# Will this change to a Trainium2 kernel pass its check?

The kernel runs 3 model parts in a row (gemma1b, dsv2, olmo1) on the 8 cores of one Trainium2 chip. It is written with Tile and Bass and kept as a source tree under src/, which a build step joins into one file. The check builds it, runs it in the instruction-level simulator with the race detector on, and compares the outputs with a reference. The source before the change passes.

## The change

~~~diff
--- a/src/common/stream.py
+++ b/src/common/stream.py
@@ -1,36 +1,35 @@
 class Stream:
-    DEPTH = 8
+    DEPTH, WINDOW, PIECE = 8, 4, 2048
     def __init__(self, tc):
-        self.tc, self.turn = tc, 0
+        self.tc, self.turn, self.flow = tc, 0, 0
         self.sems = [tc.alloc_semaphore(f"stream{i}") for i in range(self.DEPTH)]
+        self.flows = [tc.alloc_semaphore(f"flow{i}") for i in range(self.WINDOW)]
         self.left, self.ticks, self.need = tc.alloc_semaphore("left"), 0, 0
-    def sent(self, lanes, pause=()):
-        with lanes.section("sent", list(pause[:1])) as s:
+    def sent(self, lanes):
+        with lanes.section("sent", []) as s:
             s.pool.up(self.tc.nc.gpsimd.nop())
-            for t in pause:
-                self.tc.nc.gpsimd.wait_ge(s.pool.sem, s.pool.n)
-                s.pool.up(self.tc.nc.gpsimd.memset(t[:], 0.0))
             self.tc.nc.gpsimd.nop().then_inc(self.left, 1)
         self.ticks += 1
     def gate(self):
         self.need = self.ticks
-    def batch(self, *loads, queue=None):
-        queue = queue or self.tc.nc.sync
-        sem = self.sems[self.turn % self.DEPTH]
-        loads = list(loads)
+    def _issue(self, name, sem, queue, loads):
         tensors = list({id(load[0]): load[0] for load in loads}.values())
-        with self.tc.tile_critical(name=f"load{self.turn}", done={(sem, 16 * len(loads)): [t[:] for t in tensors]}):
+        with self.tc.tile_critical(name=name, done={(sem, 16 * len(loads)): [t[:] for t in tensors]}):
             if self.need:
                 queue.wait_ge(self.left, self.need)
                 self.need = 0
             for tensor, source, *dst in loads:
                 queue.dma_start(dst[0] if dst else tensor[:], source).then_inc(sem, 16)
+    def batch(self, *loads, queue=None):
+        self._issue(f"load{self.turn}", self.sems[self.turn % self.DEPTH], queue or self.tc.nc.sync, list(loads))
         self.turn += 1
     def run(self, batches):
         for loads in batches:
-            self.batch(*loads)
-def pieces(tensor, source, cuts, dst=None):
-    dst = tensor[:] if dst is None else dst
-    edges = [0, *cuts, source.shape[1]]
-    return [(tensor, source[:, a:z, :], dst[:, a:z, :]) for a, z in zip(edges, edges[1:])]
+            for tensor, source, *dst in loads:
+                dst = dst[0] if dst else tensor[:]
+                step = source.shape[1] if len(source.shape) < 3 else max(1, self.PIECE // (2 * source.shape[2]))
+                for at in range(0, source.shape[1], step):
+                    piece = slice(at, min(at + step, source.shape[1]))
+                    self._issue(f"flow{self.flow}", self.flows[self.flow % self.WINDOW], self.tc.nc.sync, [(tensor, source[:, piece], dst[:, piece])])
+                    self.flow += 1
 
--- a/src/dsv2/layer.py
+++ b/src/dsv2/layer.py
@@ -1,12 +1,9 @@
 from src.common.consts import ACT, ALU, gain
-from src.common.stream import pieces
 from src.dsv2.config import GEMMA_TILES as G, TILES
 def rows(env, name):
     return env.ins["dsv2_" + name].rearrange("(k p) n -> p k n", p=128)
 def attention_loads(env, m):
-    loads = {name: (w, rows(env, name)) for w, name in ((m.wkv, "w_kv"), (m.wq, "w_q"), (m.lift, "w_lift"))}
-    loads["w_o"] = pieces(m.wo, rows(env, "w_o"), (1,))
-    return loads
+    return {name: (w, rows(env, name)) for w, name in ((m.wkv, "w_kv"), (m.wq, "w_q"), (m.lift, "w_lift"), (m.wo, "w_o"))}
 def _fold(nc, s, m, c, w, k, freed, parts):
     g = lambda k: gain(c, "dsv2_g_a")[:, k : k + 1]
     if k + G < TILES:
--- a/src/schedule.py
+++ b/src/schedule.py
@@ -66,46 +66,36 @@
         r.gather(0, g.kvo[:])
         stream.sent(env.lanes)
         stream.gate()
-        lifts = g_layer.lift_loads(env, g)
-        stream.run(([wo], [lifts[0]], [lifts[1]]))
+        stream.run(([wo], *([load] for load in g_layer.lift_loads(env, g))))
         setup.fill_queries(nc, env.lanes, env.arena, env.c, t)
         setup.mask(nc, env.lanes, env.c, t)
         g_queries.run(env, g)
+        more, lowers = d_layer.attention_loads(env, d), g_layer.lower_loads(env, g)
+        stream.run(([more["w_kv"]], *lowers, [more["w_q"]]))
         g_entry.residual(env, g)
         g_scores.run(env, g)
         setup.load_rest(nc, env.ins, env.c, t)
         g_mix.run(env, g)
         r.scatter(1, g.yhead0[:])
         r.scatter(2, g.yhead1[:])
-        stream.sent(env.lanes)
-        stream.gate()
-        stream.batch(lifts[2])
+        d_ffn.prepare(env, d.gate0, d.gate1, d.up0, d.up1)
+        stream.run(([more["w_lift"]], [more["w_o"]], *([load] for load in d_layer.lift_loads(env, d))))
         g_attn_out.run(env, g)
         r.gather(3, g.h20[:])
         r.gather(4, g.h21[:])
-        stream.sent(env.lanes, [g.pause])
         r.gather(5, g.h2c[:])
         setup.fill_rest(nc, env.lanes, env.arena, env.c, t)
 def gemma_ffn(env, g, d):
-    stream = env.stream
-    stream.gate()
-    down0, down1 = g_layer.lower_loads(env, g)
-    more = d_layer.attention_loads(env, d)
-    stream.run(([more["w_kv"]], down0, down1, [more["w_q"]], [more["w_lift"]], more["w_o"]))
-    d_ffn.prepare(env, d.gate0, d.gate1, d.up0)
     d_keys.prepare(env, d)
     keys = d_layer.fold_kv(env, d, lambda i: range(3 * i - 12, 3 * i - 9) if i >= 4 else ())
     queries = d_layer.fold_q(env, d, lambda i: (i - 2,) if 2 <= i < 8 else range(6, 9) if i == 8 else ())
     g_ffn.first(env, g, keys, queries)
 def dsv2_attention(env, d, g, o):
     nc, tc, stream = env.nc, env.tc, env.stream
-    lifts = d_layer.lift_loads(env, d)
+    more = o_layer.loads(env, o)
     with Round(tc, [g.sumsa0[:], g.sumsa1[:], d.yall0[:], d.yall1[:], d.latall[:]]) as r:
         r.scatter(0, g.parta0[:])
         r.scatter(1, g.parta1[:])
-        stream.sent(env.lanes)
-        stream.gate()
-        stream.batch(lifts[0])
         g_ffn.lift_piece(env, g, 0, 4)
         nc.scalar.preload_act_table_set(LOG_EXP)
         g_fold.run(env, g, False, d.y0a)
@@ -113,25 +103,23 @@
         r.gather(3, d.y0a[:, FOLDED:, :])
         d_latent.run(env, d)
         r.gather(4, d.lat[:])
-        stream.sent(env.lanes, [g.pause])
-        stream.gate()
-        stream.run([load] for load in lifts[1:3])
         nc.scalar.preload_act_table_set(GELU)
         g_ffn.lift_piece(env, g, 4, 7, banks=(3, 4, 6))
-        d_ffn.prepare(env, d.up1)
         d_ffn.prepare_lower(env, d)
-        stream.batch(lifts[3])
+        stream.run(d_layer.lower_loads(env, d))
         nc.scalar.preload_act_table_set(LOG_EXP)
         d_queries.squares(env, d)
         d_queries.products(env, d, 0)
         d_queries.products(env, d, 1)
+        stream.run([load] for load in more["k"])
         d_queries.turn(env, d)
         d_keys.rotary(env, d)
         d_keys.run(env, d)
     env.nc.gpsimd.tensor_copy(env.c.y0t[:, :, :OWN], d.y0a[:])
     d_scores.run(env, d)
+    stream.run((more["qkv"][:1], more["qkv"][2:]))
 def dsv2_out(env, d, g, o):
-    stream = env.stream
+    stream, more = env.stream, o_layer.loads(env, o)
     with Round(env.tc, [d.sumsx[:], d.sums0[:], d.sums1[:], d.hall2a[:], d.hall2b0[:], d.hall2b1[:], g.sumsb[:]]) as r:
         d_mix.start(env, d)
         r.scatter(0, d.partx[:])
@@ -139,23 +127,19 @@
         r.scatter(1, d.part0[:])
         d_mix.products(env, d, 1)
         r.scatter(2, d.part1[:])
+        stream.run((more["qkv"][1:2],))
         g_ffn.lower_piece(env, g, 0, 4)
         d_attn_out.run(env, d, False)
         r.gather(3, d.h2a[:])
         g_ffn.lower_piece(env, g, 4, 9)
         r.scatter(6, g.partb[:])
+        stream.run((more["v"],))
         d_attn_out.run(env, d, True)
         r.gather(4, d.h2b0[:])
         r.gather(5, d.h2b1[:])
-        stream.sent(env.lanes, [g.pause, g.pause, g.pause])
         env.nc.scalar.preload_act_table_set(SILU)
         d_ffn.lift(env, d)
 def dsv2_ffn(env, d, g, o):
-    stream = env.stream
-    stream.gate()
-    stream.run(d_layer.lower_loads(env, d))
-    more = o_layer.loads(env, o)
-    stream.run((more["k"][:2], more["k"][2:]))
     env.nc.scalar.preload_act_table_set(LOG_EXP)
     g_fold.start(env, g, True)
     d_ffn.pack_more(env, d)
@@ -170,13 +154,10 @@
     into = [d.sumsa[:], o.hall[:], o.mixall[:], d.sumsb0[:], d.sumsb1[:], o.res[:], y0[:], y1[0][:], y1[1][:], o.rows[:]]
     with Round(tc, into) as r:
         r.scatter(0, d.parta[:])
-        env.stream.sent(env.lanes)
-        env.stream.gate()
-        more = o_layer.loads(env, o)
-        env.stream.run((more["qkv"][:1], more["qkv"][1:]))
         g_output.own(env, g, y0)
         r.to_rank0(6, g.nat[:48, :], g_output.place(y0))
         d_ffn.lift_piece(env, d, 3, 6)
+        env.stream.run((o_layer.loads(env, o)["wo"],))
         nc.scalar.preload_act_table_set(LOG_EXP)
         d_fold.first(env, d)
         o_cache.run(env, o, 0)
@@ -185,9 +166,6 @@
         o_entry.finish(env, o)
         r.gather(1, o.h[:])
         r.scatter(5, d.y1t[:, :, 0:6].rearrange("p (s n) t -> p s n t", s=8))
-        env.stream.sent(env.lanes)
-        env.stream.gate()
-        env.stream.run((more["v"], more["wo"]))
         o_scores.prepare(env, o)
         o_cache.run(env, o, 2)
         o_cache.run(env, o, 3)
~~~

## Review

The diff moves many stream loads earlier and drops sent and gate pairs in src/schedule.py. What does the schedule look like before the change up to line 80, and which rounds, allocations and plans surround the loads there?

~~~text
$ cat -n src/schedule.py | sed -n '1,80p'
1	import src.dsv2.attn_out as d_attn_out
2	import src.dsv2.ffn as d_ffn
3	import src.dsv2.fold as d_fold
4	import src.dsv2.keys as d_keys
5	import src.dsv2.latent as d_latent
6	import src.dsv2.layer as d_layer
7	import src.dsv2.mix as d_mix
8	import src.dsv2.output as d_output
9	import src.dsv2.plan as d_plan
10	import src.dsv2.queries as d_queries
11	import src.dsv2.scores as d_scores
12	import src.gemma1b.attn_out as g_attn_out
13	import src.gemma1b.entry as g_entry
14	import src.gemma1b.ffn as g_ffn
15	import src.gemma1b.fold as g_fold
16	import src.gemma1b.keys as g_keys
17	import src.gemma1b.layer as g_layer
18	import src.gemma1b.mix as g_mix
19	import src.gemma1b.output as g_output
20	import src.gemma1b.plan as g_plan
21	import src.gemma1b.queries as g_queries
22	import src.gemma1b.scores as g_scores
23	import src.olmo1.cache as o_cache
24	import src.olmo1.entry as o_entry
25	import src.olmo1.layer as o_layer
26	import src.olmo1.mix as o_mix
27	import src.olmo1.output as o_output
28	import src.olmo1.plan as o_plan
29	import src.olmo1.scores as o_scores
30	import src.olmo1.token as o_token
31	from src.common import setup
32	from src.common.consts import GELU, LOG_EXP, SILU
33	from src.common.env import Env
34	from src.common.exchange import Round, on_rank0
35	from src.dsv2.config import FOLDED, OWN, SPLIT
36	def run(tc, ins, outs, stack):
37	    env = Env(tc, ins, stack)
38	    nc = env.nc
39	    g = env.arena.lay("gemma", g_plan.TABLE)
40	    d = env.arena.lay("dsv2", d_plan.TABLE)
41	    o = env.arena.lay("olmo", o_plan.TABLE)
42	    t = setup.place(nc, env.arena)
43	    with tc.manual_schedule():
44	        gemma_attention(env, g, d, t)
45	        gemma_ffn(env, g, d)
46	        dsv2_attention(env, d, g, o)
47	        dsv2_out(env, d, g, o)
48	        dsv2_ffn(env, d, g, o)
49	        tail(env, g, d, o, outs)
50	def gemma_attention(env, g, d, t):
51	    nc, tc, stream = env.nc, env.tc, env.stream
52	    wk0, wk1, wq, wv, wo = g_layer.attention_loads(env, g)
53	    nc.scalar.preload_act_table_set(LOG_EXP)
54	    pid = nc.sync.partition_id()
55	    norm, *gains = setup.first_gains(env.ins, t)
56	    for loads in ([norm], [wk0], [wk1], gains):
57	        stream.batch(*loads, queue=nc.scalar)
58	    rows = g_entry.own_rows(env.ins, g, pid), g_entry.query_rows(env.ins, g, pid)
59	    stream.run(([rows[0]], setup.own_angles(env.ins, t, pid), [wv], [rows[1]], [wq], setup.query_angles(env.ins, env.c, t, pid)))
60	    setup.identity(nc, env.lanes, env.c, t)
61	    with Round(tc, [g.kvall[:], g.ysums0[:], g.ysums1[:], g.hall0[:], g.hall1[:], g.hallc[:]]) as r:
62	        g_entry.own(env, g, t)
63	        setup.fill_gains(nc, env.lanes, env.arena, env.c, t)
64	        setup.fill_own(nc, env.lanes, env.arena, env.c, t)
65	        g_keys.run(env, g, t)
66	        r.gather(0, g.kvo[:])
67	        stream.sent(env.lanes)
68	        stream.gate()
69	        lifts = g_layer.lift_loads(env, g)
70	        stream.run(([wo], [lifts[0]], [lifts[1]]))
71	        setup.fill_queries(nc, env.lanes, env.arena, env.c, t)
72	        setup.mask(nc, env.lanes, env.c, t)
73	        g_queries.run(env, g)
74	        g_entry.residual(env, g)
75	        g_scores.run(env, g)
76	        setup.load_rest(nc, env.ins, env.c, t)
77	        g_mix.run(env, g)
78	        r.scatter(1, g.yhead0[:])
79	        r.scatter(2, g.yhead1[:])
80	        stream.sent(env.lanes)
~~~

The lines showed that the arena is laid out from g_plan.TABLE, d_plan.TABLE and o_plan.TABLE (src/schedule.py:39-41); the loads of lines 56-59 come before the round of line 61, those of line 70 inside it. Following the import of src.dsv2.plan at line 9: at which offsets do the dsv2 weights loaded early by the diff lie?

~~~text
$ cat -n src/dsv2/plan.py | sed -n '1,80p'
1	from src.common.arena import BF16, CONST, F32, WEIGHT as W, WORK as A
2	TABLE = {
3	    "wkv": (W + 69312, [128, 16, 576], BF16),
4	    "wq": (W + 87744, [128, 16, 384], BF16),
5	    "wqr": (W + 100032, [128, 9, 128], BF16),
6	    "lift": (W + 104128, [128, 4, 512], BF16),
7	    "wo": (W + 108224, [128, 2, 2048], BF16),
8	    "gate0": (W + 116480, [128, 5568], BF16),
9	    "gate1": (W + 127616, [128, 5568], BF16),
10	    "up0": (W, [128, 5568], BF16),
11	    "up1": (W + 11136, [128, 5568], BF16),
12	    "down0": (W + 22272, [128, 6, 1024], BF16),
13	    "down1": (W + 34560, [128, 6, 1024], BF16),
14	    "wkr": (A + 25152, [128, 9, 128], BF16),
15	    "wtmp": (A + 39712, [128, 2, 576], F32),
16	    "y0a": (CONST + 5536, [128, 9, 32], BF16),
17	    "yall0": (W + 138752, [128, 8, 5, 32], BF16),
18	    "yall1": (W + 141312, [128, 8, 4, 32], BF16),
19	    "sqall": (W + 143360, [128, 9, 256], BF16),
20	    "rsq": (A + 53952, [128, 2], F32),
21	    "xga": (A + 13280, [128, 16, 6], F32),
22	    "xgb": (A + 13664, [128, 16, 26], F32),
23	    "sq": (A + 15328, [128, 9, 32], BF16),
24	    "sqa": (A + 15328, [128, 16, 6], BF16),
25	    "sqb": (A + 15520, [128, 16, 26], BF16),
26	    "lv": (A + 13280, [128, 4, 256], BF16),
27	    "rs": (A + 17376, [128, 32], F32),
28	    "lat": (A + 17504, [128, 5, 32], BF16),
29	    "latg": (A + 17824, [128, 4, 32], F32),
30	    "lsq": (A + 18336, [128, 4, 32], BF16),
31	    "lrs": (A + 18592, [128, 32], F32),
32	    "mixa": (A + 18720, [128, 2, 48], BF16),
33	    "mixb": (A + 18912, [128, 2, 208], BF16),
34	    "latall": (A + 29920, [128, 8, 5, 32], BF16),
35	    "q": (A + 32480, [128, 3, 256], BF16),
36	    "kn": (A + 34016, [128, 2, 256], BF16),
37	    "kr": (A + 16352, [128, 2, 256], BF16),
38	    "v": (A + 36064, [128, 2, 256], BF16),
39	    "t": (A + 47008, [128, 2, 256], F32),
40	    "kt": (A + 20736, [128, 2, 256], F32),
41	    "sm": (W + 146944, [128, 4, 256], F32),
42	    "st": (A + 53888, [128, 16], F32),
43	    "p": (W + 138752, [128, 4, 256], BF16),
44	    "inv": (W + 140800, [128, 2, 256], F32),
45	    "pt": (W + 144896, [128, 2, 2, 256], BF16),
46	    "partx": (A + 37088, [128, 8, 16, 6], BF16),
47	    "part0": (A + 38624, [128, 8, 8, 26], BF16),
48	    "part1": (A + 41952, [128, 8, 8, 26], BF16),
49	    "sumsx": (A + 22848, [128, 8, 16, 6], BF16),
50	    "sums0": (A + 24384, [128, 8, 8, 26], BF16),
51	    "sums1": (A + 27712, [128, 8, 8, 26], BF16),
52	    "x1": (A + 32480, [128, 16, 32], F32),
53	    "h2a": (A + 16352, [128, 16, 6], BF16),
54	    "h2b0": (A + 16544, [128, 8, 26], BF16),
55	    "h2b1": (A + 16960, [128, 8, 26], BF16),
56	    "hall2a": (A + 3328, [128, 8, 16, 6], BF16),
57	    "hall2b0": (A + 4864, [128, 8, 8, 26], BF16),
58	    "hall2b1": (A + 8192, [128, 8, 8, 26], BF16),
59	    "ha": (A + 17504, [128, 16, 48], BF16),
60	    "hb0": (A + 37088, [128, 8, 208], BF16),
61	    "hb1": (A + 40416, [128, 8, 208], BF16),
62	    "act": (A + 34560, [128, 3, 208], F32),
63	    "hida": (A + 19744, [128, 6, 48], BF16),
64	    "hidb": (A, [128, 6, 208], BF16),
65	    "parta": (A + 23232, [128, 8, 16, 6], BF16),
66	    "sumsa": (A + 24768, [128, 8, 16, 6], BF16),
67	    "partb0": (A + 37920, [128, 8, 8, 26], BF16),
68	    "partb1": (A + 41248, [128, 8, 8, 26], BF16),
69	    "sumsb0": (A + 44576, [128, 8, 8, 26], BF16),
70	    "sumsb1": (A + 47904, [128, 8, 8, 26], BF16),
71	    "y1t": (A + 51232, [128, 16, 32], BF16),
72	    "nat0": (A + 23232, [128, 1024], BF16),
73	    "nat1": (A + 20736, [128, 1024], BF16),
74	}
~~~

The table puts wkv at W+69312, wq at W+87744, up0 at W, up1 at W+11136 and down0 at W+22272, while gate1 ends at W+138752 (127616 + 5568*2). Which gemma tiles of g_plan.TABLE, imported at src/schedule.py:20, share those bytes?

~~~text
$ cat -n src/gemma1b/plan.py | sed -n '1,80p'
1	from src.common.arena import BF16, CONST, F32, WEIGHT as W, WORK as A
2	TABLE = {
3	    "wk0": (W, [128, 4, 256], BF16),
4	    "wk1": (W + 2048, [128, 5, 256], BF16),
5	    "wv": (W + 4608, [128, 9, 256], BF16),
6	    "wq": (W + 9216, [128, 9, 256], BF16),
7	    "wo": (W + 13824, [128, 2, 1152], BF16),
8	    "gate": (W + 22080, [128, 9, 864], BF16),
9	    "up0": (W + 37632, [128, 4, 864], BF16),
10	    "up1": (W + 44544, [128, 5, 864], BF16),
11	    "down0": (W + 53184, [128, 7, 640], BF16),
12	    "down1": (W + 62144, [128, 7, 512], BF16),
13	    "xo": (A, [128, 1152], BF16),
14	    "xt": (A + 2304, [128, 9, 48], F32),
15	    "sq": (A + 4032, [128, 9, 48], BF16),
16	    "xg": (A + 4896, [128, 9, 48], F32),
17	    "rs": (A + 49600, [128, 48], F32),
18	    "kprod": (A + 6624, [128, 4, 48], F32),
19	    "ksq": (A + 7392, [128, 2, 48], BF16),
20	    "krs": (A + 7584, [128, 48], F32),
21	    "kvo": (A + 7776, [128, 4, 48], BF16),
22	    "kvall": (A + 8160, [128, 8, 4, 48], BF16),
23	    "xgo": (A + 11232, [128, 9, 48], BF16),
24	    "xq": (W + 69312, [128, 2, 1152], BF16),
25	    "sqq": (W + 73920, [128, 9, 192], BF16),
26	    "xgq": (A + 20544, [128, 9, 192], BF16),
27	    "vt": (A + 47008, [128, 2, 384], BF16),
28	    "v": (A + 43168, [128, 3, 256], BF16),
29	    "qprod": (A + 15168, [128, 4, 192], F32),
30	    "qsq": (A + 18240, [128, 2, 192], BF16),
31	    "rq": (A + 19008, [128, 2], F32),
32	    "rs2": (A + 19072, [128, 48], F32),
33	    "pause": (W + 79744, [128, 1024], BF16),
34	    "qt": (A + 19776, [128, 2, 192], BF16),
35	    "sm": (A + 20544, [128, 2, 384], F32),
36	    "p": (A + 23616, [128, 2, 384], BF16),
37	    "inv": (A + 25152, [128, 192], F32),
38	    "qraw": (A + 25920, [128, 2, 192], F32),
39	    "kraw": (A + 27456, [128, 2, 48], F32),
40	    "pt": (A + 28224, [128, 3, 192], BF16),
41	    "st": (A + 29376, [128, 16], F32),
42	    "mix": (A + 29440, [128, 2, 192], BF16),
43	    "yhead0": (A + 15168, [128, 8, 5, 24], BF16),
44	    "yhead1": (A + 17088, [128, 8, 4, 24], BF16),
45	    "ysums0": (A + 49792, [128, 8, 5, 24], BF16),
46	    "ysums1": (A + 51712, [128, 8, 4, 24], BF16),
47	    "t": (A + 30208, [128, 9, 48], F32),
48	    "h20": (A + 31936, [128, 5, 32], BF16),
49	    "h21": (A + 32256, [128, 4, 32], BF16),
50	    "h2c": (A + 32512, [128, 9, 16], BF16),
51	    "x1": (A + 45280, [128, 9, 32], F32),
52	    "x1b": (CONST + 1920, [128, 9, 16], F32),
53	    "hall0": (A + 32800, [128, 8, 5, 32], BF16),
54	    "hall1": (A + 35360, [128, 8, 4, 32], BF16),
55	    "hallc": (A + 37408, [128, 8, 9, 16], BF16),
56	    "act": (A, [128, 3, 256], F32),
57	    "hida": (A + 3072, [128, 7, 256], BF16),
58	    "hidb": (A + 52096, [128, 7, 128], BF16),
59	    "parta0": (A + 6912, [128, 8, 5, 32], BF16),
60	    "parta1": (A + 9472, [128, 8, 4, 32], BF16),
61	    "partb": (A, [128, 8, 9, 16], BF16),
62	    "sumsa0": (A + 20544, [128, 8, 5, 32], BF16),
63	    "sumsa1": (A + 23104, [128, 8, 4, 32], BF16),
64	    "sumsb": (A + 49792, [128, 8, 9, 16], BF16),
65	    "fold": (A + 11520, [128, 9, 32], F32),
66	    "fsq": (A + 12672, [128, 9, 32], BF16),
67	    "nat": (A + 20736, [128, 1152], BF16),
68	}
~~~

The diff also moves the olmo loads k, qkv, v and wo (o_plan.TABLE, src/schedule.py:41). What do lines 81 to 160 of the schedule show of the moved loads' present places and of the tiles in use around them?

~~~text
$ cat -n src/schedule.py | sed -n '81,160p'
81	        stream.gate()
82	        stream.batch(lifts[2])
83	        g_attn_out.run(env, g)
84	        r.gather(3, g.h20[:])
85	        r.gather(4, g.h21[:])
86	        stream.sent(env.lanes, [g.pause])
87	        r.gather(5, g.h2c[:])
88	        setup.fill_rest(nc, env.lanes, env.arena, env.c, t)
89	def gemma_ffn(env, g, d):
90	    stream = env.stream
91	    stream.gate()
92	    down0, down1 = g_layer.lower_loads(env, g)
93	    more = d_layer.attention_loads(env, d)
94	    stream.run(([more["w_kv"]], down0, down1, [more["w_q"]], [more["w_lift"]], more["w_o"]))
95	    d_ffn.prepare(env, d.gate0, d.gate1, d.up0)
96	    d_keys.prepare(env, d)
97	    keys = d_layer.fold_kv(env, d, lambda i: range(3 * i - 12, 3 * i - 9) if i >= 4 else ())
98	    queries = d_layer.fold_q(env, d, lambda i: (i - 2,) if 2 <= i < 8 else range(6, 9) if i == 8 else ())
99	    g_ffn.first(env, g, keys, queries)
100	def dsv2_attention(env, d, g, o):
101	    nc, tc, stream = env.nc, env.tc, env.stream
102	    lifts = d_layer.lift_loads(env, d)
103	    with Round(tc, [g.sumsa0[:], g.sumsa1[:], d.yall0[:], d.yall1[:], d.latall[:]]) as r:
104	        r.scatter(0, g.parta0[:])
105	        r.scatter(1, g.parta1[:])
106	        stream.sent(env.lanes)
107	        stream.gate()
108	        stream.batch(lifts[0])
109	        g_ffn.lift_piece(env, g, 0, 4)
110	        nc.scalar.preload_act_table_set(LOG_EXP)
111	        g_fold.run(env, g, False, d.y0a)
112	        r.gather(2, d.y0a[:, :FOLDED, :])
113	        r.gather(3, d.y0a[:, FOLDED:, :])
114	        d_latent.run(env, d)
115	        r.gather(4, d.lat[:])
116	        stream.sent(env.lanes, [g.pause])
117	        stream.gate()
118	        stream.run([load] for load in lifts[1:3])
119	        nc.scalar.preload_act_table_set(GELU)
120	        g_ffn.lift_piece(env, g, 4, 7, banks=(3, 4, 6))
121	        d_ffn.prepare(env, d.up1)
122	        d_ffn.prepare_lower(env, d)
123	        stream.batch(lifts[3])
124	        nc.scalar.preload_act_table_set(LOG_EXP)
125	        d_queries.squares(env, d)
126	        d_queries.products(env, d, 0)
127	        d_queries.products(env, d, 1)
128	        d_queries.turn(env, d)
129	        d_keys.rotary(env, d)
130	        d_keys.run(env, d)
131	    env.nc.gpsimd.tensor_copy(env.c.y0t[:, :, :OWN], d.y0a[:])
132	    d_scores.run(env, d)
133	def dsv2_out(env, d, g, o):
134	    stream = env.stream
135	    with Round(env.tc, [d.sumsx[:], d.sums0[:], d.sums1[:], d.hall2a[:], d.hall2b0[:], d.hall2b1[:], g.sumsb[:]]) as r:
136	        d_mix.start(env, d)
137	        r.scatter(0, d.partx[:])
138	        d_mix.products(env, d, 0)
139	        r.scatter(1, d.part0[:])
140	        d_mix.products(env, d, 1)
141	        r.scatter(2, d.part1[:])
142	        g_ffn.lower_piece(env, g, 0, 4)
143	        d_attn_out.run(env, d, False)
144	        r.gather(3, d.h2a[:])
145	        g_ffn.lower_piece(env, g, 4, 9)
146	        r.scatter(6, g.partb[:])
147	        d_attn_out.run(env, d, True)
148	        r.gather(4, d.h2b0[:])
149	        r.gather(5, d.h2b1[:])
150	        stream.sent(env.lanes, [g.pause, g.pause, g.pause])
151	        env.nc.scalar.preload_act_table_set(SILU)
152	        d_ffn.lift(env, d)
153	def dsv2_ffn(env, d, g, o):
154	    stream = env.stream
155	    stream.gate()
156	    stream.run(d_layer.lower_loads(env, d))
157	    more = o_layer.loads(env, o)
158	    stream.run((more["k"][:2], more["k"][2:]))
159	    env.nc.scalar.preload_act_table_set(LOG_EXP)
160	    g_fold.start(env, g, True)
~~~

The tables answered: gemma gate is W+22080 to W+37632, dsv2 up1 is W+11136 to W+22272, so they share 192 bytes; wo (W+13824) lies under up1. The addresses of the olmo tiles stay open. Where are prepare, lift_loads and the arena's lay defined, and which lines name gate and up1?

~~~text
$ grep -rnE 'def (prepare|prepare_lower|lift_loads|lower_loads|attention_loads|loads|lay|place|release|lift|lift_piece|lower_piece|first)\b|\.gate\b|\.up1\b|\.gate1\b|\.gate0\b|\.up0\b' src
src/olmo1/output.py:20:def place(every):
src/olmo1/layer.py:2:def loads(env, m):
src/olmo1/scores.py:42:def prepare(env, m):
src/gemma1b/output.py:11:def place(every):
src/gemma1b/layer.py:4:def attention_loads(env, m):
src/gemma1b/layer.py:8:def lift_loads(env, m):
src/gemma1b/layer.py:10:    return (m.gate, rows(env, "w_gate")), (m.up0, up[:, :LATE, :]), (m.up1, up[:, LATE:, :])
src/gemma1b/layer.py:11:def lower_loads(env, m):
src/gemma1b/ffn.py:10:        lambda i, k: m.gate[:, k, AT[i] : AT[i] + ROWS[i]],
src/gemma1b/ffn.py:11:        lambda i, k: m.up0[:, k, AT[i] : AT[i] + ROWS[i]] if k < LATE else m.up1[:, k - LATE, AT[i] : AT[i] + ROWS[i]],
src/gemma1b/ffn.py:22:def first(env, m, early, late):
src/gemma1b/ffn.py:24:    uses = [m.hall0, m.hall1, m.gate, m.up0, m.up1, m.down0, m.down1, m.act, m.hida, m.parta0, m.parta1, *b[:7]]
src/gemma1b/ffn.py:30:        s.release(m.hall0, m.hall1, m.gate, m.up0, m.up1, m.act, *b[:3])
src/gemma1b/ffn.py:33:def lift_piece(env, m, first, last, banks=(0, 1, 2)):
src/gemma1b/ffn.py:35:    with lanes.section("gemma.lift", [m.hallc, m.gate, m.up0, m.up1, m.act, m.hidb, *b[: min(3, last - first)]]) as s:
src/gemma1b/ffn.py:37:def lower_piece(env, m, first, last):
src/schedule.py:68:        stream.gate()
src/schedule.py:81:        stream.gate()
src/schedule.py:91:    stream.gate()
src/schedule.py:95:    d_ffn.prepare(env, d.gate0, d.gate1, d.up0)
src/schedule.py:107:        stream.gate()
src/schedule.py:117:        stream.gate()
src/schedule.py:121:        d_ffn.prepare(env, d.up1)
src/schedule.py:155:    stream.gate()
src/schedule.py:174:        env.stream.gate()
src/schedule.py:189:        env.stream.gate()
src/common/arena.py:12:    def lay(self, prefix, table):
src/common/order.py:71:    def release(self, *tensors):
src/common/setup.py:23:def place(nc, arena):
src/common/ffn.py:2:def lift(nc, s, banks, tiles, depth, gate, up, moving, act_fn, act, hidden, columns, split=0, between=None):
src/dsv2/layer.py:6:def attention_loads(env, m):
src/dsv2/layer.py:38:def lift_loads(env, m):
src/dsv2/layer.py:40:    for name, tensors in (("w_gate", (m.gate0, m.gate1)), ("w_up", (m.up0, m.up1))):
src/dsv2/layer.py:44:def lower_loads(env, m):
src/dsv2/fold.py:12:def first(env, m):
src/dsv2/ffn.py:5:def prepare(env, *tensors):
src/dsv2/ffn.py:8:def prepare_lower(env, m):
src/dsv2/ffn.py:14:        *(lambda i, k, w=w: w[k // 8][:, 684 * (k % 8) + 128 * i : 684 * (k % 8) + 128 * i + 128] for w in ((m.gate0, m.gate1), (m.up0, m.up1))),
src/dsv2/ffn.py:25:def lift(env, m):
src/dsv2/ffn.py:28:    with env.lanes.section("dsv2.lift", [m.ha, m.gate0, m.gate1, m.up0, m.up1, m.act, m.hida, *b[:7]]) as s:
(48 lines in all)
~~~

The tables place every tile by arena offsets (src/common/arena.py is the import in line 1 of both plans). What does lay do: are overlapping tiles of the tables ordered against each other?

~~~text
$ cat -n src/common/arena.py | sed -n '1,60p'
1	from types import SimpleNamespace
2	from concourse import mybir
3	BF16, F32 = mybir.dt.bfloat16, mybir.dt.float32
4	CONST, WORK, WEIGHT, END = 0, 7616, 61696, 212800
5	class Arena:
6	    def __init__(self, nc, stack):
7	        self.nc = nc
8	        self.base = -(-nc.sbuf_base // 64) * 64
9	        self.slab = stack.enter_context(nc.sbuf_tensor("arena", [128, END // 4], F32, align_bytes=64))
10	        assert nc.sbuf_base - self.base >= END, (nc.sbuf_base, self.base)
11	        self.banks = [stack.enter_context(nc.psum_tensor(f"bank{i}", [128, 512], F32)) for i in range(8)]
12	    def lay(self, prefix, table):
13	        out = {}
14	        for name, (at, shape, dtype) in table.items():
15	            size = 2 if dtype == BF16 else 4
16	            for n in shape[1:]:
17	                size *= n
18	            assert at % 32 == 0 and at + size <= END, (prefix, name, at, size)
19	            out[name] = self.nc.alloc_sbuf_tensor_at(f"{prefix}_{name}", shape, dtype, offset=self.base + at)
20	        return SimpleNamespace(**out)
21	def half(bank):
22	    return bank[:, :].bitcast(BF16)
~~~

The grep showed prepare at src/dsv2/ffn.py:5 and prepare_lower at line 8, and the arena's lay fixes addresses and asserts alignment and the arena's end, with no check of overlap. Which columns of up1 does prepare write, and on what engine?

~~~text
$ cat -n src/dsv2/ffn.py | sed -n '1,50p'
1	from src.common import ffn
2	from src.common.consts import ACT, ALU
3	from src.dsv2.config import FIRST, HIDDEN_ROWS, OWN, SPLIT, TILES
4	TILES_ROWS = list(enumerate(HIDDEN_ROWS))
5	def prepare(env, *tensors):
6	    for t in tensors:
7	        env.nc.gpsimd.memset(t[:, 8 * 684 :], 0.0)
8	def prepare_lower(env, m):
9	    for t in (m.down0, m.down1):
10	        env.nc.gpsimd.memset(t[:, 5, :], 0.0)
11	def _lift(nc, s, m, banks, tiles, hid, moving, columns, split):
12	    return ffn.lift(
13	        nc, s, banks, tiles, TILES,
14	        *(lambda i, k, w=w: w[k // 8][:, 684 * (k % 8) + 128 * i : 684 * (k % 8) + 128 * i + 128] for w in ((m.gate0, m.gate1), (m.up0, m.up1))),
15	        moving,
16	        ACT.Silu, lambda i: m.act[:, i, :], lambda i: hid[: HIDDEN_ROWS[i], i, :], columns, split,
17	    )
18	def _lower(nc, s, m, banks, outs, hid, out, ready, columns, beside=None, halves=None, sent=()):
19	    ffn.lower(
20	        nc, s, banks, outs, 6,
21	        lambda n, k: (m.down0, m.down1)[n // SPLIT][:, k, 128 * (n % SPLIT) : 128 * (n % SPLIT) + 128],
22	        lambda k: hid[:, k, :], ready,
23	        out, columns, lambda bank: bank.rearrange("p (c t) -> p c t", c=8), halves, beside=beside, sent=sent,
24	    )
25	def lift(env, m):
26	    nc, b = env.nc, env.banks
27	    n, last_rows = 8 * FIRST, HIDDEN_ROWS[-1]
28	    with env.lanes.section("dsv2.lift", [m.ha, m.gate0, m.gate1, m.up0, m.up1, m.act, m.hida, *b[:7]]) as s:
29	        pe, act, dve = s.pe, s.act, s.dve
30	        clear = dve.up(nc.vector.memset(m.hida[:, 5, :], 0.0))
31	        tiles = range(len(HIDDEN_ROWS))
32	        def products(into, i, halves, w):
33	            for k in range(8 * halves.start, 8 * halves.stop):
34	                stationary = w[k // 8][:, 684 * (k % 8) + 128 * i : 684 * (k % 8) + 128 * i + 128]
35	                last = nc.tensor.matmul(into, stationary, m.ha[:, k, :], start=k == 0, stop=k == TILES - 1)
36	            return last
37	        for i in tiles:
38	            last = products(b[0][:, n * i : n * i + n], i, slice(0, 2), (m.gate0, m.gate1))
39	        gates = pe.up(last)
40	        for i in tiles:
41	            products(b[1 + i][:, :n], i, slice(0, 1), (m.up0, m.up1))
42	        ups = [pe.up(products(b[1 + i][:, :n], i, slice(1, 2), (m.up0, m.up1))) for i in tiles]
43	        nc.scalar.wait_ge(pe.sem, gates)
44	        lit = m.act[:].rearrange("p a b -> p (a b)")
45	        nc.scalar.activation(lit[:, : 5 * n], b[0][:, : 5 * n], ACT.Silu)
46	        done = act.up(nc.scalar.activation(lit[:last_rows, 5 * n : 6 * n], b[0][:last_rows, 5 * n : 6 * n], ACT.Silu))
47	        nc.vector.wait_ge(act.sem, done)
48	        nc.vector.wait_ge(dve.sem, clear)
49	        for i in tiles:
50	            rows = HIDDEN_ROWS[i]
~~~

The arena lines showed no ordering by address. src/common/order.py, which the grep showed for release at line 71, likely holds the section. What do section and release pass to tile_critical?

~~~text
$ cat -n src/common/order.py | sed -n '1,80p'
1	ENGINES = {"pe": "tensor", "act": "scalar", "dve": "vector", "pool": "gpsimd"}
2	class Engine:
3	    def __init__(self, engines, line, engine):
4	        self.engines, self.line, self.engine, self.waits = engines, line, engine, []
5	    def wait_ge(self, sem, count):
6	        if self.engines.section:
7	            self.waits.append((sem, count))
8	            self.engines.section.lines[self.line].learn(sem, count)
9	        else:
10	            self.engine.wait_ge(sem, count)
11	    def flush(self):
12	        for sem, count in self.waits:
13	            self.engine.wait_ge(sem, count)
14	        self.waits = []
15	    def __getattr__(self, name):
16	        op = getattr(self.engine, name)
17	        section = self.engines.section
18	        if not section or not callable(op):
19	            return op
20	        def call(*args, **kwargs):
21	            first, self.waits = self.waits[:1], self.waits[1:]
22	            self.flush()
23	            ins = op(*args, **kwargs)
24	            for sem, count in first:
25	                ins.wait_op(sem, count, "sem-ge")
26	            section.lines[self.line].touch(ins, [*args, *kwargs.values()])
27	            return ins
28	        return call if name not in ("lower_ap", "preload_act_table_set") else op
29	class Engines:
30	    def __init__(self, nc):
31	        self.nc, self.section = nc, None
32	        for line, name in ENGINES.items():
33	            setattr(self, name, Engine(self, line, getattr(nc, name)))
34	    def __getattr__(self, name):
35	        return getattr(self.nc, name)
36	class Line:
37	    def __init__(self, section, sem):
38	        self.section, self.sem, self.n = section, sem, 0
39	        self.order, self.open, self.last = {}, [], {}
40	        self.known, self.marks = {}, [{}]
41	    def learn(self, sem, count):
42	        for line in self.section.lines.values():
43	            if line.sem is sem:
44	                seen = {**(line.marks[count] if count <= line.n else {}), line: count}
45	                self.known |= {other: max(n, self.known.get(other, 0)) for other, n in seen.items()}
46	    def touch(self, ins, operands):
47	        self.order[ins.ins.name] = at = len(self.order)
48	        self.open += [(at, x.tensor.name) for x in operands if hasattr(x, "tensor")]
49	    def up(self, ins):
50	        ins.then_inc(self.sem, 1)
51	        self.n += 1
52	        at = self.order.get(ins.ins.name, -1)
53	        self.last |= {name: self.n for i, name in self.open if i <= at}
54	        self.open = [(i, name) for i, name in self.open if i > at]
55	        self.marks.append({**self.known, self: self.n})
56	        return self.n
57	class Section:
58	    def __init__(self, tc, engines, name, sems, uses):
59	        self.tc, self.engines, self.name, self.uses, self.done = tc, engines, name, list(uses), {}
60	        self.lines = {e: Line(self, sems[e]) for e in ENGINES}
61	        self.early = set()
62	    def __enter__(self):
63	        self.pe, self.act, self.dve, self.pool = self.lines.values()
64	        self.ctx = self.tc.tile_critical(name=self.name, done=self.done)
65	        self.ctx.__enter__()
66	        self.engines.section = self
67	        return self
68	    def free(self, line, count, *tensors):
69	        self.done.setdefault((line.sem, count), []).extend(t[:] for t in tensors)
70	        self.early |= {id(t) for t in tensors}
71	    def release(self, *tensors):
72	        for line in self.lines.values():
73	            if line.n:
74	                self.free(line, line.n, *tensors)
75	    def warm(self):
76	        self.pool.up(self.tc.nc.gpsimd.nop())
77	    def tick(self, line):
78	        engine = getattr(self.engines, next(ENGINES[e] for e in ENGINES if self.lines[e] is line))
79	        engine.wait_ge(line.sem, line.n)
80	        line.up(engine.nop())
~~~

The grep named the readers of gate at src/gemma1b/ffn.py:10, 24 and 35, but not their order. At what point do first and lift_piece read gate?

~~~text
$ cat -n src/gemma1b/ffn.py | sed -n '1,50p'
1	from src.common import ffn
2	from src.common.consts import ACT
3	from src.gemma1b.config import FIRST, HIDDEN_TILES, LATE, OWN, SPLIT, TILES
4	TILES_ROWS = [(i, rows) for i, (_, rows) in enumerate(HIDDEN_TILES)]
5	AT = [at for at, _ in HIDDEN_TILES]
6	ROWS = [rows for _, rows in HIDDEN_TILES]
7	def _lift(nc, s, m, banks, tiles, hid, moving, columns, split=0, between=None):
8	    return ffn.lift(
9	        nc, s, banks, tiles, TILES,
10	        lambda i, k: m.gate[:, k, AT[i] : AT[i] + ROWS[i]],
11	        lambda i, k: m.up0[:, k, AT[i] : AT[i] + ROWS[i]] if k < LATE else m.up1[:, k - LATE, AT[i] : AT[i] + ROWS[i]],
12	        moving,
13	        ACT.Gelu_apprx_tanh, lambda i: m.act[:, i, :], lambda i: hid[: ROWS[i], i, :], columns, split, between=between,
14	    )
15	def _lower(nc, s, m, banks, outs, hid, out, ready, columns, halves=None, between=None):
16	    down = lambda n, k: m.down0[: ROWS[k], k, 128 * n : 128 * n + 128] if n < SPLIT else m.down1[: ROWS[k], k, 128 * (n - SPLIT) : 128 * (n - SPLIT) + 128]
17	    ffn.lower(
18	        nc, s, banks, outs, len(ROWS), down,
19	        lambda k: hid[: ROWS[k], k, :], ready,
20	        out, columns, lambda bank: bank.rearrange("p (c t) -> p c t", c=8), halves, between,
21	    )
22	def first(env, m, early, late):
23	    nc, b = env.nc, env.banks
24	    uses = [m.hall0, m.hall1, m.gate, m.up0, m.up1, m.down0, m.down1, m.act, m.hida, m.parta0, m.parta1, *b[:7]]
25	    uses += {id(t): t for t in (*early[0], *late[0])}.values()
26	    with env.lanes.section("gemma.ffn", uses) as s:
27	        s.warm()
28	        moving = lambda k: m.hall0[:, :, k, :] if k < SPLIT else m.hall1[:, :, k - SPLIT, :]
29	        ready = _lift(nc, s, m, b[0:6], TILES_ROWS, m.hida, moving, 8 * FIRST, SPLIT, lambda i: early[1](s, i))
30	        s.release(m.hall0, m.hall1, m.gate, m.up0, m.up1, m.act, *b[:3])
31	        out = ffn.in_halves(SPLIT, m.parta0, m.parta1)
32	        _lower(nc, s, m, b[3:7], range(TILES), m.hida, out, ready, 8 * FIRST, (SPLIT, m.parta0, m.parta1), lambda i: late[1](s, i))
33	def lift_piece(env, m, first, last, banks=(0, 1, 2)):
34	    nc, lanes, b = env.nc, env.lanes, [env.banks[i] for i in banks]
35	    with lanes.section("gemma.lift", [m.hallc, m.gate, m.up0, m.up1, m.act, m.hidb, *b[: min(3, last - first)]]) as s:
36	        _lift(nc, s, m, b[0:3], TILES_ROWS[first:last], m.hidb, lambda k: m.hallc[:, :, k, :], 8 * (OWN - FIRST))
37	def lower_piece(env, m, first, last):
38	    nc, lanes, b = env.nc, env.lanes, env.banks
39	    with lanes.section("gemma.lower", [m.hidb, (m.down0, m.down1)[first // SPLIT], (m.down0, m.down1)[(last - 1) // SPLIT], m.partb, *b[3 : 3 + min(3, last - first)]]) as s:
40	        _lower(nc, s, m, b[3:6], range(first, last), m.hidb, lambda n: m.partb[:, :, n, :], (), 8 * (OWN - FIRST))
~~~

The grep showed lift_loads at src/dsv2/layer.py:38 with up1 as a target at line 40. Do its loads write the last 96 columns of up1 that lie on the gemma gate?

~~~text
$ cat -n src/dsv2/layer.py | sed -n '1,55p'
1	from src.common.consts import ACT, ALU, gain
2	from src.common.stream import pieces
3	from src.dsv2.config import GEMMA_TILES as G, TILES
4	def rows(env, name):
5	    return env.ins["dsv2_" + name].rearrange("(k p) n -> p k n", p=128)
6	def attention_loads(env, m):
7	    loads = {name: (w, rows(env, name)) for w, name in ((m.wkv, "w_kv"), (m.wq, "w_q"), (m.lift, "w_lift"))}
8	    loads["w_o"] = pieces(m.wo, rows(env, "w_o"), (1,))
9	    return loads
10	def _fold(nc, s, m, c, w, k, freed, parts):
11	    g = lambda k: gain(c, "dsv2_g_a")[:, k : k + 1]
12	    if k + G < TILES:
13	        term = m.wtmp[:, k % 2, : w.shape[2]]
14	        if k - 2 in freed:
15	            nc.scalar.wait_ge(s.dve.sem, freed[k - 2])
16	        nc.vector.wait_ge(s.act.sem, s.act.up(nc.scalar.activation(term, w[:, k + G, :], ACT.Copy, scale=g(k + G))))
17	    for to, columns in parts:
18	        if k + G < TILES:
19	            ins = nc.vector.scalar_tensor_tensor(to, columns(w[:, k, :]), g(k), columns(term), ALU.mult, ALU.add)
20	        else:
21	            ins = nc.vector.tensor_scalar(to, columns(w[:, k, :]), g(k), None, ALU.mult)
22	        freed[k] = s.dve.up(ins)
23	def fold_kv(env, m, tiles):
24	    freed = {}
25	    def work(s, i):
26	        for k in tiles(i):
27	            rotary = m.wkr[:, k, :].rearrange("p (r e) -> p r e", r=2), lambda ap: ap[:, 512:576].unsqueeze(1).to_broadcast([128, 2, 64])
28	            _fold(env.nc, s, m, env.c, m.wkv, k, freed, [(m.wkv[:, k, :512], lambda ap: ap[:, :512]), rotary])
29	    return (m.wkv, m.wkr, m.wtmp, env.c.gain), work
30	def fold_q(env, m, tiles):
31	    freed = {}
32	    heads = lambda ap: ap.rearrange("p (h e) -> p h e", h=2)
33	    def work(s, i):
34	        for k in tiles(i):
35	            rotary = heads(m.wqr[:, k, :]), lambda ap: heads(ap)[:, :, 128:192]
36	            _fold(env.nc, s, m, env.c, m.wq, k, freed, [(heads(m.wq[:, k, :])[:, :, :128], lambda ap: heads(ap)[:, :, :128]), rotary])
37	    return (m.wq, m.wqr, m.wtmp, env.c.gain), work
38	def lift_loads(env, m):
39	    out = []
40	    for name, tensors in (("w_gate", (m.gate0, m.gate1)), ("w_up", (m.up0, m.up1))):
41	        for i, t in enumerate(tensors):
42	            out.append((t, rows(env, name)[:, 8 * i : 8 * i + 8, :], t[:, : 8 * 684].rearrange("p (k n) -> p k n", k=8)))
43	    return out
44	def lower_loads(env, m):
45	    out = []
46	    for i, t in enumerate((m.down0, m.down1)):
47	        down = env.ins["dsv2_w_down"][:, 1024 * i : 1024 * i + 1024]
48	        out.append([(t, down[:640, :].rearrange("(k p) n -> p k n", p=128), t[:, :5, :]), (t, down[640:, :], t[:44, 5, :])])
49	    return out
~~~

Prepare zeroes columns 5472 to 5567 of up1 (src/dsv2/ffn.py:7), which are W+22080 to W+22272, the head of gate; the dsv2 up1 load stops at column 5472 but covers gemma wo. Who reads gemma wo, xq and sqq, over which the diff now loads dsv2 weights earlier, and does any reader follow those loads?

~~~text
$ grep -rnE '\b(m|g)\.(wo|xq|sqq|wq|pause)\b|^def ' src/gemma1b
src/gemma1b/mix.py:3:def run(env, m):
src/gemma1b/mix.py:5:    with env.lanes.section("gemma.mix", [m.v, m.pt, m.mix, m.wo, m.yhead0, m.yhead1, *b[:2], *b[3:8]]) as s:
src/gemma1b/mix.py:16:            lambda n, k: m.wo[:, k, 128 * n : 128 * n + 128],
src/gemma1b/queries.py:4:def run(env, m):
src/gemma1b/queries.py:6:    uses = [m.xgq, m.sqq, m.wq, m.qprod, m.qraw, m.qsq, m.qt, m.rq, c.ones, c.gain, c.eps, c.csq, b[6], b[1], b[3]]
src/gemma1b/queries.py:12:                last = nc.tensor.matmul(bank[:, :Q], m.wq[:, k, 128 * part : 128 * part + 128], m.xgq[:, k, :], start=k == 0, stop=k == TILES - 1)
src/gemma1b/queries.py:21:                nc.tensor.matmul(b[3][:ROWS, 2 + g : 3 + g], m.sqq[:, k, rows], c.ones[:, 0:1], start=k == 0, stop=k == TILES - 1)
src/gemma1b/output.py:5:def rows(env, m):
src/gemma1b/output.py:9:def buffer(env):
src/gemma1b/output.py:11:def place(every):
src/gemma1b/output.py:13:def own(env, m, every):
src/gemma1b/output.py:15:def store(env, every, out, after):
src/gemma1b/layer.py:2:def rows(env, name):
src/gemma1b/layer.py:4:def attention_loads(env, m):
src/gemma1b/layer.py:7:    return (m.wk0, k[:, :EARLY, :]), (m.wk1, k[:, EARLY:, :]), (m.wq, runs("w_q")), (m.wv, runs("w_v")), (m.wo, rows(env, "w_o"))
src/gemma1b/layer.py:8:def lift_loads(env, m):
src/gemma1b/layer.py:11:def lower_loads(env, m):
src/gemma1b/fold.py:4:def run(env, m, second, out):
src/gemma1b/fold.py:7:def _view(m, second):
src/gemma1b/fold.py:10:def start(env, m, second):
src/gemma1b/fold.py:24:def finish(env, m, second, out):
src/gemma1b/ffn.py:7:def _lift(nc, s, m, banks, tiles, hid, moving, columns, split=0, between=None):
src/gemma1b/ffn.py:15:def _lower(nc, s, m, banks, outs, hid, out, ready, columns, halves=None, between=None):
src/gemma1b/ffn.py:22:def first(env, m, early, late):
src/gemma1b/ffn.py:33:def lift_piece(env, m, first, last, banks=(0, 1, 2)):
src/gemma1b/ffn.py:37:def lower_piece(env, m, first, last):
src/gemma1b/scores.py:4:def run(env, m):
src/gemma1b/attn_out.py:4:def run(env, m):
src/gemma1b/heads.py:4:def leave(nc, s, sq, raw, lo, hi, gains, ready):
src/gemma1b/heads.py:11:def products(nc, s, raw, cs, prod, counts):
src/gemma1b/heads.py:18:def sums(nc, s, out, prod, counts):
src/gemma1b/heads.py:22:def share(nc, s, out, of_x, ready):
src/gemma1b/heads.py:25:def factor(nc, s, out, of_head, bias, shared, ready):
src/gemma1b/entry.py:6:def own_rows(ins, m, pid):
src/gemma1b/entry.py:8:def query_rows(ins, m, pid):
src/gemma1b/entry.py:10:    return m.xq, mine.rearrange("o p g d -> (o p) g d"), m.xq[:ROWS, :, :]
src/gemma1b/entry.py:11:def _turned(nc, s, bank, rows, tokens, ident):
src/gemma1b/entry.py:16:def own(env, m, t):
src/gemma1b/entry.py:31:def query_uses(env, m, t):
src/gemma1b/entry.py:32:    return [m.xq, m.xgq, m.sqq, t.norm32, env.c.ident, env.banks[4], env.banks[5]]
(46 lines in all)
~~~

Section passes its done map to tile_critical, but the lines read did not show whether Tile orders by bytes or by tensor. What do the docs say on overlapping allocations, on reuse of a done semaphore such as flow0, and on a read of bytes written through another tensor?

~~~text
$ grep -rnE 'overlap|another tensor|other tensor|stale|tile_critical|done=|alloc_sbuf_tensor_at|race detector|uninit|unwritten' docs
(library or docs, not printed)
~~~

The grep showed gemma wo used in src/gemma1b/mix.py:5, and g_mix.run stands before the early up1 load; calls of query_uses, which names xq, were not shown. A docs line (05-dma-engines.md) warns of two DMAs in flight that share one semaphore; Tile's order for it and for overlaps stays open here. Does the check report a bad read of gate?

## Verdict

1. The change calls prepare with up1 before g_attn_out; before, src/schedule.py:121 called it after lift_piece(env, g, 4, 7) at line 120.
2. src/dsv2/ffn.py:7 writes up1 columns 5472 to 5567. From W+11136 (src/dsv2/plan.py:11) that is W+22080 to W+22272.
3. Gemma gate starts at W+22080 (src/gemma1b/plan.py:8), so the memset covers columns 0 to 95 of gate[:, 0, :]. The gate load precedes it in program order (src/schedule.py:70). g_ffn.first and both lift_piece calls read gate later (src/gemma1b/ffn.py:10). No reload of gate stands between in the lines read. This hazard should fire, and weighs most: the bytes are now up1's, so the matmul is a bad read. Without such ownership tracking it would be wrong values.
4. The dsv2 up1 load ends at column 5472 (src/dsv2/layer.py:42), so it misses gate. It covers gemma wo at W+13824 to W+18432, but wo is used in src/gemma1b/mix.py:5, and g_mix.run precedes the load: closed in program order. Gate1 ends at W+138752, where yall0 begins: closed.
5. Open: the wkv load now precedes g_entry.residual and lies on xq and sqq; sqq's queries section precedes it, but the calls of query_uses were not read. Also open: reuse of the four flow semaphores, sync-queue blocking without the gates, and the olmo loads, whose plan was not read. Tile's ordering of overlapping bytes is likely, not read.

Forecast: bad read.

## The check

~~~text
tile_stack_gemma1b_dsv2_olmo1.py: 48 modules, 1954 lines
E   concourse.bass_interp.WorkerFailure: Worker process crashed during simulation: 1 (exit code 1), 2 (exit code 1), 3 (exit code 1), 4 (exit code 1), 5 (exit code 1), 6 (exit code 1), 7 (exit code 1), 8 (exit code 1)
E   Worker 1 raised RuntimeError: Attempt to read data for sbuf tensor timed_kernel/gemma_gate_116 (id: 29) accessed memory that's potentially conflicting with
E     - timed_kernel/dsv2_up1_184 (debug: Some(OpDebugInfo(OpDebugInfoData { op_name: None, tensorizer_id: None, filename: Some("tile_stack_gemma1b_dsv2_olmo1.py"), lineno: Some(22), bass_funcname: Some("common_arena__Arena.lay"), kernel_name: Some("test_tile_stack_gemma1b_dsv2_olmo1:timed_kernel"), 
E    [len(self.mem_ids) = 208]
E   caused by RuntimeError: in instruction I-1260: OpDebugInfo(OpDebugInfoData { op_name: None, tensorizer_id: None, filename: Some("tile_stack_gemma1b_dsv2_olmo1.py"), lineno: Some(87), bass_funcname: Some("common_order__Engine.__getattr__.<locals>.call"), kernel_name: Some("test_tile_stack_gemma1b_dsv2_olmo1:timed_kernel"), 
E   (The other workers' errors are in this exception's `raised`, and on stderr.)
1 failed
~~~

## Finding the cause

The check reported the conflict of a read of gemma_gate with dsv2_up1, which agrees with the memset over the head of gate. In the changed src/schedule.py, where do prepare with up1 and the lift_piece calls now stand, so that the memset can return behind the last of them?

~~~text
$ cat -n src/schedule.py | sed -n '60,125p'
60	    setup.identity(nc, env.lanes, env.c, t)
61	    with Round(tc, [g.kvall[:], g.ysums0[:], g.ysums1[:], g.hall0[:], g.hall1[:], g.hallc[:]]) as r:
62	        g_entry.own(env, g, t)
63	        setup.fill_gains(nc, env.lanes, env.arena, env.c, t)
64	        setup.fill_own(nc, env.lanes, env.arena, env.c, t)
65	        g_keys.run(env, g, t)
66	        r.gather(0, g.kvo[:])
67	        stream.sent(env.lanes)
68	        stream.gate()
69	        stream.run(([wo], *([load] for load in g_layer.lift_loads(env, g))))
70	        setup.fill_queries(nc, env.lanes, env.arena, env.c, t)
71	        setup.mask(nc, env.lanes, env.c, t)
72	        g_queries.run(env, g)
73	        more, lowers = d_layer.attention_loads(env, d), g_layer.lower_loads(env, g)
74	        stream.run(([more["w_kv"]], *lowers, [more["w_q"]]))
75	        g_entry.residual(env, g)
76	        g_scores.run(env, g)
77	        setup.load_rest(nc, env.ins, env.c, t)
78	        g_mix.run(env, g)
79	        r.scatter(1, g.yhead0[:])
80	        r.scatter(2, g.yhead1[:])
81	        d_ffn.prepare(env, d.gate0, d.gate1, d.up0, d.up1)
82	        stream.run(([more["w_lift"]], [more["w_o"]], *([load] for load in d_layer.lift_loads(env, d))))
83	        g_attn_out.run(env, g)
84	        r.gather(3, g.h20[:])
85	        r.gather(4, g.h21[:])
86	        r.gather(5, g.h2c[:])
87	        setup.fill_rest(nc, env.lanes, env.arena, env.c, t)
88	def gemma_ffn(env, g, d):
89	    d_keys.prepare(env, d)
90	    keys = d_layer.fold_kv(env, d, lambda i: range(3 * i - 12, 3 * i - 9) if i >= 4 else ())
91	    queries = d_layer.fold_q(env, d, lambda i: (i - 2,) if 2 <= i < 8 else range(6, 9) if i == 8 else ())
92	    g_ffn.first(env, g, keys, queries)
93	def dsv2_attention(env, d, g, o):
94	    nc, tc, stream = env.nc, env.tc, env.stream
95	    more = o_layer.loads(env, o)
96	    with Round(tc, [g.sumsa0[:], g.sumsa1[:], d.yall0[:], d.yall1[:], d.latall[:]]) as r:
97	        r.scatter(0, g.parta0[:])
98	        r.scatter(1, g.parta1[:])
99	        g_ffn.lift_piece(env, g, 0, 4)
100	        nc.scalar.preload_act_table_set(LOG_EXP)
101	        g_fold.run(env, g, False, d.y0a)
102	        r.gather(2, d.y0a[:, :FOLDED, :])
103	        r.gather(3, d.y0a[:, FOLDED:, :])
104	        d_latent.run(env, d)
105	        r.gather(4, d.lat[:])
106	        nc.scalar.preload_act_table_set(GELU)
107	        g_ffn.lift_piece(env, g, 4, 7, banks=(3, 4, 6))
108	        d_ffn.prepare_lower(env, d)
109	        stream.run(d_layer.lower_loads(env, d))
110	        nc.scalar.preload_act_table_set(LOG_EXP)
111	        d_queries.squares(env, d)
112	        d_queries.products(env, d, 0)
113	        d_queries.products(env, d, 1)
114	        stream.run([load] for load in more["k"])
115	        d_queries.turn(env, d)
116	        d_keys.rotary(env, d)
117	        d_keys.run(env, d)
118	    env.nc.gpsimd.tensor_copy(env.c.y0t[:, :, :OWN], d.y0a[:])
119	    d_scores.run(env, d)
120	    stream.run((more["qkv"][:1], more["qkv"][2:]))
121	def dsv2_out(env, d, g, o):
122	    stream, more = env.stream, o_layer.loads(env, o)
123	    with Round(env.tc, [d.sumsx[:], d.sums0[:], d.sums1[:], d.hall2a[:], d.hall2b0[:], d.hall2b1[:], g.sumsb[:]]) as r:
124	        d_mix.start(env, d)
125	        r.scatter(0, d.partx[:])
~~~

The calls of query_uses were left open in the forecast: where is it called, so that the early wkv load over xq can be judged?

~~~text
$ grep -rnE 'query_uses|\.xq\b|\.sqq\b|\.pause\b|d_ffn\.prepare|lift_piece' src
src/gemma1b/queries.py:6:    uses = [m.xgq, m.sqq, m.wq, m.qprod, m.qraw, m.qsq, m.qt, m.rq, c.ones, c.gain, c.eps, c.csq, b[6], b[1], b[3]]
src/gemma1b/queries.py:21:                nc.tensor.matmul(b[3][:ROWS, 2 + g : 3 + g], m.sqq[:, k, rows], c.ones[:, 0:1], start=k == 0, stop=k == TILES - 1)
src/gemma1b/ffn.py:33:def lift_piece(env, m, first, last, banks=(0, 1, 2)):
src/gemma1b/entry.py:10:    return m.xq, mine.rearrange("o p g d -> (o p) g d"), m.xq[:ROWS, :, :]
src/gemma1b/entry.py:31:def query_uses(env, m, t):
src/gemma1b/entry.py:32:    return [m.xq, m.xgq, m.sqq, t.norm32, env.c.ident, env.banks[4], env.banks[5]]
src/gemma1b/entry.py:34:    return [_turned(env.nc, s, env.banks[4 + g], m.xq[:ROWS, g, :], ROWS, env.c.ident[:ROWS, :ROWS]) for g in range(2)]
src/gemma1b/entry.py:41:    s.act.up(norms.squares(nc, m.sqq[:, :, at], x))
src/gemma1b/keys.py:8:    with lanes.section("gemma.keys", uses + entry.query_uses(env, m, t)) as s:
src/schedule.py:81:        d_ffn.prepare(env, d.gate0, d.gate1, d.up0, d.up1)
src/schedule.py:99:        g_ffn.lift_piece(env, g, 0, 4)
src/schedule.py:107:        g_ffn.lift_piece(env, g, 4, 7, banks=(3, 4, 6))
src/schedule.py:108:        d_ffn.prepare_lower(env, d)
src/schedule.py:148:    d_ffn.lift_piece(env, d, 0, 3, split=SPLIT)
src/schedule.py:159:        d_ffn.lift_piece(env, d, 3, 6)
src/dsv2/ffn.py:63:def lift_piece(env, m, first, last, split=0):
~~~

The call of query_uses is in src/gemma1b/keys.py:8, and g_keys.run stands at src/schedule.py:65, before the wkv load at line 74, so that hazard is closed in program order. Prepare with up1 is at line 81 and the lift pieces end at line 107. Does the check pass once that memset stands behind line 107?

The message names a read of gemma_gate whose bytes were last written through dsv2_up1. Gate starts at W+22080 (src/gemma1b/plan.py:8). Dsv2 up1 starts at W+11136 with 5568 bf16 columns (src/dsv2/plan.py:11) and ends at W+22272, so its last 96 columns lie on columns 0 to 95 of gate[:, 0, :]. The changed src/schedule.py:81 passes d.up1 to prepare, whose memset (src/dsv2/ffn.py:7) zeroes exactly those columns after the gate load of line 69. The gemma lift products read gate afterwards, from g_ffn.first at line 92 and from lift_piece at lines 99 and 107. Before the change this memset followed the last lift_piece. The up1 load itself stops at column 5472, so it may stay early; only the memset must wait.

~~~diff
--- a/src/schedule.py
+++ b/src/schedule.py
@@ -78,7 +78,7 @@
         g_mix.run(env, g)
         r.scatter(1, g.yhead0[:])
         r.scatter(2, g.yhead1[:])
-        d_ffn.prepare(env, d.gate0, d.gate1, d.up0, d.up1)
+        d_ffn.prepare(env, d.gate0, d.gate1, d.up0)
         stream.run(([more["w_lift"]], [more["w_o"]], *([load] for load in d_layer.lift_loads(env, d))))
         g_attn_out.run(env, g)
         r.gather(3, g.h20[:])
@@ -105,6 +105,7 @@
         r.gather(4, d.lat[:])
         nc.scalar.preload_act_table_set(GELU)
         g_ffn.lift_piece(env, g, 4, 7, banks=(3, 4, 6))
+        d_ffn.prepare(env, d.up1)
         d_ffn.prepare_lower(env, d)
         stream.run(d_layer.lower_loads(env, d))
         nc.scalar.preload_act_table_set(LOG_EXP)
~~~

The conflict between gemma_gate and dsv2_up1 should go, since the memset of the 96 columns now follows the last gemma lift piece. The check likely passes; the olmo loads and the reuse of the flow semaphores were not read and remain the doubt.

~~~text
tile_stack_gemma1b_dsv2_olmo1.py: 48 modules, 1955 lines
Relative error of output 0 in the simulator: 5.159e-03
Relative error of output 1 in the simulator: 6.776e-03
Relative error of output 2 in the simulator: 7.658e-03
1 passed
~~~

The fix was run again with one part left out at a time (lines of the changed kernel):
- src/schedule.py:81: needed; without it: E   concourse.bass_interp.WorkerFailure: Worker process crashed during simulation: 1 (exit code 1), 2 (exit code 1), 3 (exit code 1), 4 (exit code 1), 5 (exit code 1), 6 (exit code 1), 7 (exit code 1)
- src/schedule.py:108: needed; without it: E   concourse.bass_interp.WorkerFailure: Worker process crashed during simulation: 1 (exit code 1), 2 (exit code 1), 3 (exit code 1), 4 (exit code 1), 5 (exit code 1), 6 (exit code 1), 7 (exit code 1)

## Why

In src/dsv2/plan.py, up1 starts at W+11136 and holds 5568 bf16 columns, so it ends at W+22272, while gemma's gate starts at W+22080 (src/gemma1b/plan.py). The 192 shared bytes are up1's last 96 columns, which prepare zeroes (src/dsv2/ffn.py:7). The change called prepare on up1 at src/schedule.py:81, after the gate load at line 69 and before g_ffn.first and both gemma lift_piece calls. The check stopped at a read of gemma_gate potentially conflicting with dsv2_up1. With that memset returned behind the second lift_piece and up1's load left early, the check passed; leaving out either part of the patch failed, with printed output that names no tensor.

In these runs the kernel failed with up1's padding memset between gate's load and gemma's lift products, and passed with it after the last of them.

Read before the verdict: src/schedule.py:1-80, src/dsv2/plan.py:1-80, src/gemma1b/plan.py:1-80, src/schedule.py:81-160, src/common/arena.py:1-60, src/dsv2/ffn.py:1-50, src/common/order.py:1-80, src/gemma1b/ffn.py:1-50, src/dsv2/layer.py:1-55.
